# Will this change to a Trainium2 kernel pass its check?

The kernel runs 3 model parts in a row (beit, qwen317, starcoder3) on the 8 cores of one Trainium2 chip. It is written with Tile and Bass and kept as a source tree under src/, which a build step joins into one file. The check builds it, runs it in the instruction-level simulator with the race detector on, and compares the outputs with a reference. The source before the change passes.

## The change

~~~diff
--- a/src/common/exchange.py
+++ b/src/common/exchange.py
@@ -1,9 +1,11 @@
 def scatter(k, x, out, in_):
-    return k.nc.gpsimd.remote_dma_broadcast_einops(
+    k.nc.gpsimd.remote_dma_broadcast_einops(
         out, in_, remote_sem=k.s.got[x], local_sem=k.s.sent[x], rearrange="R (S p) m f -> S (R p) m f", sizes={"p": 16})
+    if x in k.s.went:
+        k.nc.gpsimd.sem_inc(k.s.went[x], 1)
 def gather(k, x, out, in_):
-    return k.nc.gpsimd.remote_dma_broadcast_einops(
+    k.nc.gpsimd.remote_dma_broadcast_einops(
         out, in_, remote_sem=k.s.got[x], local_sem=k.s.sent[x], repeat="R p m f -> S p m R f")
 def grant(k, c):
-    return k.nc.gpsimd.remote_sem_update_broadcast(remote_sem=k.s.credit[c], local_sem=k.s.credit_sent[c])
+    k.nc.gpsimd.remote_sem_update_broadcast(remote_sem=k.s.credit[c], local_sem=k.s.credit_sent[c])
 
--- a/src/common/sems.py
+++ b/src/common/sems.py
@@ -1,6 +1,7 @@
 from types import SimpleNamespace
 LOADS = 10
 EXCHANGES = 34
+WENT = (10, 15, 16)
 def take(tc):
     one = tc.alloc_semaphore
     many = lambda name, n: [one(f"{name}{i}") for i in range(n)]
@@ -18,6 +19,7 @@
         res=one("res"), res2=one("res2"),
         end=one("end"),
         got=many("got", EXCHANGES), sent=many("sent", EXCHANGES),
+        went={x: one(f"went{x}") for x in WENT},
         credit=many("credit", 1), credit_sent=many("credit_sent", 1),
     )
 
--- a/src/common/stream.py
+++ b/src/common/stream.py
@@ -13,6 +13,8 @@
             nc.sync.dma_start(dst, src).then_inc(ring[i % LOADS], 16)
             k.dmas = i + 1
         k.load[name] = (k.dmas - min(len(dmas), LOADS), k.dmas)
+def behind(k, x):
+    return (k.s.went[x], 1) if x in k.s.went else (k.s.sent[x], 16)
 def landed(k, eng, *names):
     for name in names:
         for i in range(*k.load[name]):
--- a/src/order/qwen.py
+++ b/src/order/qwen.py
@@ -79,7 +79,7 @@
     at = b_mlp.down(k, at._replace(w=beit_down), 2, 4, turned2, 30)
     nc.sync.wait_ge(*attention_done)
     up = [load for i, gate in enumerate((None, None, (s.pw, 2 * at.w))) for load in star.loads(k, i, gate)]
-    stream.issue(k, up, pauses={4: (s.sent[14], 16), 8: (s.sent[15], 16)})
+    stream.issue(k, up, pauses={4: stream.behind(k, 14), 8: stream.behind(k, 15)})
     norm.table(k)
     step[0] = q_tok.enter_finish(k, at, 1, 14)
     q_mlp.block(k, w + 2, w, 0, 1, 0, 13)
@@ -92,7 +92,7 @@
         q_mlp.block(k, w, w, 1, 0, h, 14)
     nc.sync.wait_ge(s.pw, 2 * w + 2)
     down = [load for i, gate in enumerate((None, None, None, (s.pw, 2 * w + 4))) for load in star.loads(k, 3 + i, gate)]
-    stream.issue(k, down, pauses={3: (s.sent[16], 16), 12: (s.sent[18], 16)})
+    stream.issue(k, down, pauses={6: stream.behind(k, 16), 12: stream.behind(k, 18)})
     q_mlp.block(k, w + 1, w, 1, 1, 0, 14)
     norm.table(k)
     n = at.n
--- a/src/order/start.py
+++ b/src/order/start.py
@@ -25,5 +25,5 @@
     stream.issue(k, qwen.loads(k, ("o", "gate0")), 3)
     nc.sync.wait_ge(s.cp, 12)
     stream.issue(k, qwen.loads(k, ("gate1", "up0", "up1", "down0", "down1"), (s.sent[7], 16)),
-                 pauses={4: (s.sent[8], 16), 7: (s.sent[9], 16), 11: (s.sent[10], 16), 15: (s.sent[13], 16)})
+                 pauses={4: stream.behind(k, 8), 7: stream.behind(k, 9), 11: stream.behind(k, 10), 15: stream.behind(k, 13)})
 
~~~

## Review

The change replaces some waits on sent semaphores with waits on new went semaphores that gpsimd increments right after queuing a scatter. src/order/qwen.py holds two of the three changed pause sites; src/order/start.py line 28 holds pauses on sent 8, 9, 10, 13. This read asks what the lines of src/order/qwen.py issue from the sync wait on attention_done onwards.

~~~text
$ cat -n src/order/qwen.py | sed -n '80,108p'
80	    nc.sync.wait_ge(*attention_done)
81	    up = [load for i, gate in enumerate((None, None, (s.pw, 2 * at.w))) for load in star.loads(k, i, gate)]
82	    stream.issue(k, up, pauses={4: (s.sent[14], 16), 8: (s.sent[15], 16)})
83	    norm.table(k)
84	    step[0] = q_tok.enter_finish(k, at, 1, 14)
85	    q_mlp.block(k, w + 2, w, 0, 1, 0, 13)
86	    q_mlp.block(k, w + 2, w, 0, 1, 1, 13, turn(0, w + 2))
87	    w = w + 1
88	    at = q_mlp.down(k, step[0]._replace(w=w + 2), 0, w + 1, turned[0], 10)
89	    q_attn.send(k, 15, 0, (at.w - 2, at.w - 1))
90	    w = at.w
91	    for h in range(2):
92	        q_mlp.block(k, w, w, 1, 0, h, 14)
93	    nc.sync.wait_ge(s.pw, 2 * w + 2)
94	    down = [load for i, gate in enumerate((None, None, None, (s.pw, 2 * w + 4))) for load in star.loads(k, 3 + i, gate)]
95	    stream.issue(k, down, pauses={3: (s.sent[16], 16), 12: (s.sent[18], 16)})
96	    q_mlp.block(k, w + 1, w, 1, 1, 0, 14)
97	    norm.table(k)
98	    n = at.n
99	    step[0] = s_tok.arrive_sum(k, q_tok.leave(k, at, 0, 15), 0, n)
100	    first = turn(1, w + 1)
101	    def center():
102	        first()
103	        step[0] = s_tok.arrive_center(k, step[0], 0)
104	    q_mlp.block(k, w + 1, w, 1, 1, 1, 14, center)
105	    step[0] = s_tok.arrive_finish(k, step[0], 0, 17)
106	    at = q_mlp.down(k, step[0]._replace(w=w + 2), 1, w + 1, turned[1], 11)
107	    q_attn.send(k, 16, 1, (at.w - 2, at.w - 1))
108	    return at, beit_down
~~~

Lines 80 to 108 showed pauses on sent 14, 15, 16 and 18, with load gates on pw; the diff moves the pause on 16 from index 3 to 6. This read asks how src/common/stream.py turns pauses, gates and rings into sync waits.

~~~text
$ cat -n src/common/stream.py | sed -n '1,26p'
1	from src.common.sems import LOADS
2	def issue(k, loads, depth=LOADS, pauses={}):
3	    nc, ring, base = k.nc, k.s.ld, k.dmas
4	    for name, dmas, gate in loads:
5	        if gate is not None:
6	            nc.sync.wait_ge(*gate)
7	        for dst, src in dmas:
8	            i = k.dmas
9	            if i - base in pauses:
10	                nc.sync.wait_ge(*pauses[i - base])
11	            if i >= depth:
12	                nc.sync.wait_ge(ring[(i - depth) % LOADS], 16 * ((i - depth) // LOADS + 1))
13	            nc.sync.dma_start(dst, src).then_inc(ring[i % LOADS], 16)
14	            k.dmas = i + 1
15	        k.load[name] = (k.dmas - min(len(dmas), LOADS), k.dmas)
16	def landed(k, eng, *names):
17	    for name in names:
18	        for i in range(*k.load[name]):
19	            eng.wait_ge(k.s.ld[i % LOADS], 16 * (i // LOADS + 1))
20	def by_features(dst, w, h, n=1):
21	    rows = w.rearrange("(h p j) n -> h p j n", p=128, j=8)
22	    return [(dst[:, j:j + n, :], rows[h, :, j:j + n, :]) for j in range(0, 8, n)]
23	def by_rows(dst, w, block, to=None):
24	    part = lambda b: slice(1024 * b, 1024 * b + 1024)
25	    rows = w.rearrange("(c p) n -> c p n", p=128)
26	    return [(dst[:, c, part(block if to is None else to)], rows[c, :, part(block)]) for c in range(rows.shape[0])]
~~~

src/common/stream.py places each pause as a sync wait_ge ahead of the numbered DMA. This grep asks where in src/ the semaphore lists sent, got and credit, and the functions scatter, gather and grant, appear.

~~~text
$ grep -rnE 'exchange\.|s\.sent|s\.got|credit|EXCHANGES' src
src/starcoder3/tokens.py:24:    exchange.gather(k, x, spread((t.shall0, t.shall1)[m][:]), t.shs[:, own, :].rearrange("p (m t) c -> p m (t c)", t=16))
src/starcoder3/tokens.py:31:            nc.tensor.wait_ge(s.got[x_in], 16)
src/starcoder3/mlp.py:13:        nc.tensor.wait_ge(s.got[x], 16)
src/starcoder3/mlp.py:37:        exchange.scatter(k, x, t.sgot[:, m:m + 1, piece], t.spart[:, m:m + 1, piece])
src/qwen317/tokens.py:18:    exchange.gather(k, x, spread(t.qz[:])[:, m:m + 1], t.qzs[:, own, :].rearrange("p (m t) c -> p m (t c)", t=16))
src/qwen317/tokens.py:24:    nc.tensor.wait_ge(s.got[x], 16)
src/qwen317/tokens.py:36:    exchange.gather(k, x, spread(t.qhall[:])[:, m:m + 1], t.qhs[:, own, :].rearrange("p (m t) c -> p m (t c)", t=16))
src/qwen317/tokens.py:41:    nc.tensor.wait_ge(s.got[x_in], 16)
src/qwen317/mlp.py:12:        nc.tensor.wait_ge(s.got[x], 16)
src/qwen317/mlp.py:42:                     lambda c, cols: t.qdown_w[:, c, base + cols.start:base + cols.stop], 6, part(k, m)[:, base:base + 1024], ((s.sent[sent], 16),),
src/qwen317/attention.py:62:    exchange.scatter(k, x, k.t.qgot[:, m:m + 1, :], part(k, m)[:].unsqueeze(1))
src/qwen317/qkv.py:9:    nc.tensor.wait_ge(s.got[x], 16)
src/schedule.py:16:        done |= {(k.s.got[24], 16): [getattr(t, n)[:] for n in star_plan.UNDER_OUT]}
src/schedule.py:17:        done |= {(k.s.got[19 + i], first.LANDED): [k.y[i][:, :]] for i in range(2)}
src/schedule.py:18:        done |= {(k.s.got[x], 2 * first.LANDED): [getattr(t, f"sout{i}")[:]] for i, (_, _, x) in enumerate(star_plan.PIECES)}
src/schedule.py:36:    for x in range(sems.EXCHANGES):
src/schedule.py:37:        nc.gpsimd.wait_ge(s.sent[x], first.SENT if x in (19, 20) else 16)
src/schedule.py:38:    nc.gpsimd.wait_ge(s.credit_sent[0], 16)
src/common/first.py:19:            g.remote_dma(place(rank), source, remote_sem=s.got[x], local_sem=s.sent[x], pid=first.pnc, routing_id=arm.pa.rid, dma_engine_mask=ENGINES)
src/common/first.py:21:                g.sem_inc(s.got[x], LANDED)
src/common/exchange.py:3:        out, in_, remote_sem=k.s.got[x], local_sem=k.s.sent[x], rearrange="R (S p) m f -> S (R p) m f", sizes={"p": 16})
src/common/exchange.py:6:        out, in_, remote_sem=k.s.got[x], local_sem=k.s.sent[x], repeat="R p m f -> S p m R f")
src/common/exchange.py:8:    return k.nc.gpsimd.remote_sem_update_broadcast(remote_sem=k.s.credit[c], local_sem=k.s.credit_sent[c])
src/common/sems.py:3:EXCHANGES = 34
src/common/sems.py:20:        got=many("got", EXCHANGES), sent=many("sent", EXCHANGES),
src/common/sems.py:21:        credit=many("credit", 1), credit_sent=many("credit_sent", 1),
src/order/qwen.py:34:            eng.wait_ge(s.sent[x], 16)
src/order/qwen.py:82:    stream.issue(k, up, pauses={4: (s.sent[14], 16), 8: (s.sent[15], 16)})
src/order/qwen.py:95:    stream.issue(k, down, pauses={3: (s.sent[16], 16), 12: (s.sent[18], 16)})
src/order/start.py:27:    stream.issue(k, qwen.loads(k, ("gate1", "up0", "up1", "down0", "down1"), (s.sent[7], 16)),
src/order/start.py:28:                 pauses={4: (s.sent[8], 16), 7: (s.sent[9], 16), 11: (s.sent[10], 16), 15: (s.sent[13], 16)})
src/order/star.py:55:            eng.wait_ge(s.sent[x], 16)
src/order/star.py:86:    nc.gpsimd.wait_ge(s.sent[26], 16)
src/order/front.py:12:    exchange.grant(k, 0)
src/order/front.py:15:    nc.gpsimd.wait_ge(s.credit[0], 16)
src/beit/mlp.py:17:        nc.tensor.wait_ge(k.s.got[x], 16)
src/beit/mlp.py:29:    exchange.gather(k, x, tiles_of(k, "bhall", tiles).rearrange("p (m r t) c -> p m r (t c)", r=8, t=16),
src/beit/mlp.py:33:    nc.tensor.wait_ge(s.got[x], 16)
src/beit/mlp.py:53:                 tiles_of(k, "bpart", (m,))[:, 0, :], ((k.s.sent[sent], 16),), halves)
src/beit/mlp.py:58:    exchange.scatter(k, x, tiles_of(k, "bgot" if tiles[0] >= 3 else "blate", tiles), tiles_of(k, "bpart", tiles))
(42 lines in all)
~~~

The grep gave uses of sent as a wait in src/schedule.py, the mlp files of beit and qwen317, src/order/qwen.py, src/order/start.py and src/order/star.py. This read asks what src/schedule.py declares and waits for at the end.

~~~text
$ cat -n src/schedule.py | sed -n '1,40p'
1	from types import SimpleNamespace
2	from src.beit import plan as beit_plan
3	from src.common import arena, consts, first, sems
4	from src.common.types import BF, F32
5	from src.order import front, qwen, star, start
6	from src.qwen317 import plan as qwen_plan
7	from src.starcoder3 import plan as star_plan
8	def run(tc, ins, outs):
9	    nc = tc.nc
10	    base = -(-nc.sbuf_base // 32) * 32
11	    with nc.sbuf_tensor("arena", [128, arena.SBUF // 2], BF), nc.psum_tensor("psum", [128, 4096], F32) as psum:
12	        t = arena.place(nc, base, consts.ROWS + beit_plan.ROWS + qwen_plan.ROWS + star_plan.ROWS)
13	        k = SimpleNamespace(tc=tc, nc=nc, ins=ins, outs=outs, s=sems.take(tc), t=t, psum=psum, load={}, dmas=0)
14	        k.y = [nc.dram_tensor(f"y{i}", list(outs[i].shape), BF) for i in range(2)]
15	        done = {(k.s.end, 4): [v[:] for n, v in vars(t).items() if n[:4] != "sout" and n not in star_plan.UNDER_OUT] + [psum[:, :]]}
16	        done |= {(k.s.got[24], 16): [getattr(t, n)[:] for n in star_plan.UNDER_OUT]}
17	        done |= {(k.s.got[19 + i], first.LANDED): [k.y[i][:, :]] for i in range(2)}
18	        done |= {(k.s.got[x], 2 * first.LANDED): [getattr(t, f"sout{i}")[:]] for i, (_, _, x) in enumerate(star_plan.PIECES)}
19	        with tc.tile_critical(name="layers", done=done):
20	            start.begin(k)
21	            at = front.attention(k)
22	            at, *turned = front.handover(k, at)
23	            at, *before = qwen.attention(k, at, *turned)
24	            at, beit_down = qwen.mlp(k, at, *before)
25	            star.mlp(k, at, beit_down)
26	            finish(k)
27	        with tc.If(nc.sync.partition_id() == 0):
28	            for i in (1, 0):
29	                nc.sync.dma_start(outs[i][:, :], k.y[i][:, :])
30	            for i, (a, b, _) in enumerate(star_plan.PIECES):
31	                for c in range(a, b):
32	                    row, col = 128 * (c // 3), 1024 * (c % 3)
33	                    nc.sync.dma_start(outs[2][row:row + 128, col:col + 1024].rearrange("t (h f) -> t h f", h=2), getattr(t, f"sout{i}")[:, :, c - a, :])
34	def finish(k):
35	    nc, s = k.nc, k.s
36	    for x in range(sems.EXCHANGES):
37	        nc.gpsimd.wait_ge(s.sent[x], first.SENT if x in (19, 20) else 16)
38	    nc.gpsimd.wait_ge(s.credit_sent[0], 16)
39	    for eng in (nc.tensor, nc.scalar, nc.vector, nc.gpsimd):
40	        eng.drain().then_inc(s.end, 1)
~~~

src/schedule.py line 19 wraps all phases in one tile_critical, and lines 36 to 37 wait on each sent, so sent 10, 15, 16 remain waited for. Hazards opened: star weights landing early over live tiles, went increments running before data leaves, and blocked sync. This read asks where src/common/arena.py places memory.

~~~text
$ cat -n src/common/arena.py | sed -n '1,28p'
1	from types import SimpleNamespace
2	from src.common.types import BF, F32
3	SBUF = 212_640
4	FIXED, BEIT_W, ACTS, QWEN_W = 0, 18_432, 43_008, 113_664
5	def stack(offset, born, dies, *items):
6	    rows = []
7	    for name, shape, dtype in items:
8	        size = 4 if dtype is F32 else 2
9	        for d in shape[1:]:
10	            size *= d
11	        rows.append((name, shape, dtype, offset, -(-size // 32) * 32, born, dies))
12	        offset += -(-size // 32) * 32
13	    return rows
14	def check(rows):
15	    for i, (name, _, _, at, size, born, dies) in enumerate(rows):
16	        assert at + size <= SBUF, (name, at + size)
17	        for other, _, _, at2, size2, born2, dies2 in rows[:i]:
18	            assert name != other and (at + size <= at2 or at2 + size2 <= at or dies < born2 or dies2 < born), (name, other)
19	def place(nc, base, rows):
20	    check(rows)
21	    return SimpleNamespace(**{name: nc.alloc_sbuf_tensor_at(name, shape, dtype, offset=base + at) for name, shape, dtype, at, *_ in rows})
22	def wide(k, w):
23	    return k.psum[:, w % 2 * 1024:w % 2 * 1024 + 1024]
24	def narrow(k, n):
25	    b = 4 + n % 4
26	    return k.psum[:, b * 512:b * 512 + 512]
27	def narrow16(k, n):
28	    return narrow(k, n).bitcast(BF)
~~~

src/common/arena.py places tiles by fixed offset and lets lifetimes of rows disjoint by phase share bytes. This read asks which star tiles the down loads write, at what offsets, and in what order.

~~~text
$ cat -n src/starcoder3/plan.py | sed -n '1,37p'
1	from src.common import arena
2	from src.common.arena import stack
3	from src.common.stream import by_features, by_rows
4	from src.common.types import BF, F32
5	A, Q = arena.ACTS, arena.QWEN_W
6	ROWS = [
7	    *stack(14_848, 0, 9, ("srow", [1, 768], BF)),
8	    *stack(17_664, 0, 9, ("pick", [33, 32], BF)),
9	    *stack(Q, 4, 7, ("sup0_w", [128, 16, 768], BF)),
10	    *stack(arena.BEIT_W + 12_288, 5, 7, ("sup1_w", [128, 8, 768], BF)),
11	    *stack(Q + 24_576, 6, 7, *((f"sdown{i}_w", [128, 6, 1024], BF) for i in range(3))),
12	    *stack(A + 10_240, 5, 6, ("shall0", [128, 128, 24], BF)),
13	    *stack(Q + 89_088, 6, 7, ("shall1", [128, 128, 24], BF)),
14	    *stack(A + 37_376, 5, 7, ("sx", [128, 32, 24], F32), ("shs", [128, 32, 24], BF)),
15	    *stack(Q + 86_016, 6, 7, ("shr", [128, 2, 768], BF)),
16	    *stack(A, 7, 7, ("spart", [128, 2, 3072], BF)),
17	    *stack(Q + 61_440, 6, 7, ("shidt", [128, 2, 768], BF)),
18	    *stack(A + 42_752, 7, 7, ("srows", [80, 6, 512], BF)),
19	    *stack(Q + 73_728, 7, 7, ("sgot", [128, 2, 3072], BF)),
20	    *stack(arena.BEIT_W, 7, 7, *((f"sout{i}", [128, 2, n, 512], BF) for i, n in enumerate((2, 1, 1, 1, 1)))),
21	]
22	PIECES = ((0, 2, 27), (2, 3, 28), (3, 4, 29), (4, 5, 32), (5, 6, 33))
23	UNDER_OUT = ("qact", "qhr", "qhidt", "qn", "qsw", "qv", "qkt", "qp", "bqkv_w", "bo_w", "bup_w", "bdown_w", "sup1_w")
24	def loads(k, part, gate):
25	    up, t = k.ins["starcoder3_w_up"], k.t
26	    if part < 2:
27	        chunks = [d for h in range(2) for d in by_features(t.sup0_w[:, 8 * h:8 * h + 8, :], up, h, 2)]
28	        yield f"sup{part}", (chunks[:5], chunks[5:])[part], gate
29	    elif part == 2:
30	        yield "sup2", by_features(t.sup1_w, up, 2, 2), gate
31	        yield "sbias", [(t.qrows[32:33, :], k.ins["starcoder3_b_down"][:].unsqueeze(0))], None
32	    else:
33	        i = max(0, part - 4)
34	        rows = by_rows(getattr(t, f"sdown{i}_w"), k.ins["starcoder3_w_down"], i, 0)
35	        yield f"sdown{i}" if part > 3 else "sdown", (rows[:3], rows[3:], rows, rows)[part - 3], gate
36	def up_weight(k, j, cols):
37	    return k.t.sup0_w[:, j, cols] if j < 16 else k.t.sup1_w[:, j - 16, cols]
~~~

In src/starcoder3/plan.py, rows 0 to 2 of sdown0_w are part 3, rows 3 to 5 part 4, sdown1_w part 5 and sdown2_w part 6, from offset QWEN_W + 24576; so pause 3 falls ahead of part 4, and 6 ahead of part 5. This read asks which qwen tiles share those bytes.

~~~text
$ cat -n src/qwen317/plan.py | sed -n '1,55p'
1	from src.common import arena
2	from src.common.arena import stack
3	from src.common.stream import by_features, by_rows
4	from src.common.types import BF, F32
5	VECTORS = ("qwen317_g_a", "qwen317_g_m", "starcoder3_g_m", "starcoder3_b_m")
6	STARTS = (0, 16, 32, 56, 80)
7	A = arena.ACTS
8	ROWS = [
9	    *stack(4_160, 0, 9, ("qvec", [128, 80], BF), ("qvecf", [128, 80], F32), ("qms", [128, 2, 3], F32), ("qy", [128, 32, 16], BF)),
10	    *stack(arena.QWEN_W, 0, 3, ("qq_w", [128, 16, 256], BF), ("qkv_w", [128, 2, 16, 128], BF), ("qo_w", [128, 2, 2048], BF)),
11	    *stack(arena.QWEN_W + 24_576, 0, 5, ("qgu_w", [128, 2, 16, 768], BF)),
12	    *stack(arena.QWEN_W + 73_728, 1, 5, ("qdown_w", [128, 6, 2048], BF)),
13	    *stack(arena.BEIT_W, 3, 3, ("qn", [128, 3, 128], F32), ("qsw", [128, 3, 128], F32), ("qv", [128, 3, 128], F32),
14	           ("qkt", [128, 3, 256], BF), ("qp", [128, 4, 256], BF)),
15	    *stack(A, 3, 3, ("qrot", [128, 2, 384], BF), ("qval", [128, 2, 128], BF), ("qpts", [128, 2, 512], BF), ("qmix", [128, 2, 256], BF)),
16	    *stack(arena.QWEN_W + 93_184, 0, 0, ("qgs", [128, 2, 2, 128], F32)),
17	    *stack(A + 62_720, 0, 3, ("qcg", [128, 2, 3, 128], F32), ("qsg", [128, 2, 3, 128], F32), ("qcs", [128, 2, 2, 64], BF), ("qg", [128, 2, 128], BF)),
18	    *stack(A + 62_720, 5, 9, ("qrows", [33, 3072], BF)),
19	    *stack(6_144, 2, 3, ("qz", [128, 256, 8], BF)),
20	    *stack(A + 42_752, 4, 5, ("qhall", [128, 256, 16], BF)),
21	    *stack(A + 50_944, 2, 5, ("qhs", [128, 32, 16], BF), ("qzs", [128, 32, 8], BF)),
22	    *stack(A + 52_480, 2, 6, ("qx", [128, 32, 16], F32)),
23	    *stack(A + 16_384, 3, 6, ("qgot", [128, 2, 2048], BF)),
24	    *stack(A + 30_720, 3, 6, ("qpart0", [128, 2048], BF)),
25	    *stack(A + 6_144, 3, 6, ("qpart1", [128, 2048], BF)),
26	    *stack(arena.BEIT_W, 5, 5, ("qact", [128, 2, 768], F32), ("qhr", [128, 2, 768], BF), ("qhidt", [128, 2, 768], BF)),
27	]
28	def loads(k, names, gate=None):
29	    t, w = k.t, lambda n: k.ins[f"qwen317_w_{n}"]
30	    for name in names:
31	        n, i = name.rstrip("01"), int(name[-1]) if name[-1] in "01" else 0
32	        if n in "qkv":
33	            dst, rows = {"q": (t.qq_w, 4), "k": (t.qkv_w[:, 0], 8), "v": (t.qkv_w[:, 1], 8)}[n]
34	            dmas = [d for h in range(2) for d in by_features(dst[:, 8 * h:8 * h + 8, :], w(n), h, rows)]
35	        elif n == "o":
36	            dmas = by_rows(t.qo_w, w(n), 0) + by_rows(t.qo_w, w(n), 1)
37	        elif n == "down":
38	            dmas = by_rows(t.qdown_w, w(n), i)
39	        else:
40	            dmas = by_features(t.qgu_w[:, ("gate", "up").index(n), 8 * i:8 * i + 8, :], w(n), i, 2)
41	        yield f"qw{name}", dmas, gate
42	        gate = None
43	def small(k, eng):
44	    ins, t, sem = k.ins, k.t, k.s.vec2
45	    for i, n in enumerate(("cos", "sin")):
46	        eng.dma_start(t.qcs[:, i], ins[f"qwen317_{n}"].rearrange("(m t) d -> t m d", t=128)).then_inc(sem, 16)
47	    for i, n in enumerate(("g_qn", "g_kn")):
48	        eng.dma_start(t.qg[:, i], ins[f"qwen317_{n}"][:].unsqueeze(0).to_broadcast([128, 128])).then_inc(sem, 16)
49	def weights(k, c):
50	    return k.t.qq_w[:, c, :], k.t.qkv_w[:, :, c, :]
51	def vec(k, name):
52	    i = VECTORS.index(name)
53	    return k.t.qvecf[:, STARTS[i]:STARTS[i + 1]]
54	def part(k, m):
55	    return (k.t.qpart0, k.t.qpart1)[m]
~~~

In src/qwen317/plan.py qgu_w starts at QWEN_W + 24576 and dies at phase 5; qpart1 lies at ACTS + 6144 and star's spart, from ACTS, covers it. Possible hazard: spart writes may need the order after scatter 16's read of qpart1. This read asks what the sent waits at src/order/star.py 55 cover.

~~~text
$ cat -n src/order/star.py | sed -n '1,80p'
1	from src.beit import mlp as b_mlp
2	from src.beit.config import REST
3	from src.common import first, norm
4	from src.common.evac import by_act, by_dve
5	from src.common.rows import rows
6	from src.common.stream import landed
7	from src.qwen317 import tokens as q_tok
8	from src.starcoder3 import mlp as s_mlp, tokens as s_tok
9	def mlp(k, at, beit_down):
10	    nc, s, t = k.nc, k.s, k.t
11	    step, turned = [at], []
12	    def turn(m, made):
13	        def stage():
14	            turned.append(step[0].n)
15	            step[0] = s_mlp.turn(k, step[0], m, made, 0)
16	        return stage
17	    def rest(m, made):
18	        def stage():
19	            n = step[0].n
20	            step[0] = s_mlp.turn(k, step[0], m, made, 1)
21	            nc.tensor.wait_ge(s.fn[n % 4], n // 4 + 1)
22	        return stage
23	    def enter():
24	        n = step[0].n
25	        y1_done.append((s.fn[n % 4], n // 4 + 1))
26	        step[0] = s_tok.arrive_sum(k, q_tok.leave(k, step[0], 1, 16), 1, n)
27	    def center():
28	        step[0] = s_tok.arrive_center(k, step[0], 1)
29	    def finish():
30	        step[0] = s_tok.arrive_finish(k, step[0], 1, 18)
31	        b_mlp.table(k)
32	    def up0():
33	        w = step[0].w
34	        s_mlp.block(k, w, 0, 0, 17, {16: enter, 22: center})
35	        norm.table(k)
36	        s_mlp.block(k, w, 0, 1, 17, {6: turn(0, w), 11: finish})
37	        step[0] = step[0]._replace(w=w + 1)
38	        return w
39	    def down(m, i, x, **more):
40	        w = step[0].w
41	        s_mlp.down(k, step[0], m, i, turned[m], x, **more)
42	        step[0] = step[0]._replace(w=w + 1)
43	    def leave(m, i, x):
44	        step[0], gate = s_tok.leave(k, step[0], m, i, x)
45	        gates.append(gate)
46	    def all_rows(y, out, ready, copies):
47	        n = step[0].n
48	        step[0] = rows(k, step[0], y, out, ready, copies)
49	        return [(s.fn[q % 4], q // 4 + 1) for q in range(n, step[0].n)]
50	    y1_done, gates = [], []
51	    b_mlp.table(k)
52	    made = up0()
53	    for eng in (nc.scalar, nc.vector):
54	        for x in (15, 16):
55	            eng.wait_ge(s.sent[x], 16)
56	    b_mlp.send(k, 12, REST, [beit_down])
57	    down(0, 0, 21, between=rest(0, made))
58	    y1 = all_rows(t.qy[:], t.qrows[:32, :2048], y1_done[0], (by_act, by_dve))
59	    nc.scalar.wait_ge(*y1[0])
60	    nc.scalar.copy(t.qrows[:32, 2048:], t.qrows[:32, :1024]).then_inc(s.res2, 1)
61	    for gate in y1:
62	        nc.gpsimd.wait_ge(*gate)
63	    first.send(k, [((), 20, first.rows_of(k.y[1]), t.qrows[:32, :2048])])
64	    down(0, 1, 22)
65	    made = step[0].w
66	    step[0] = step[0]._replace(w=made + 1)
67	    s_mlp.block(k, made, 1, 0, 18)
68	    step[0] = b_mlp.leave(k, step[0], (12,), REST, 0)
69	    s_mlp.block(k, made, 1, 1, 18, {12: turn(1, made)})
70	    y0 = all_rows(t.by[:], t.brows[:], (s.nd, step[0].dve), (by_dve,))
71	    first.send(k, [(y0, 19, first.rows_of(k.y[0]), t.brows[:])])
72	    down(0, 2, 23)
73	    nc.tensor.wait_ge(*y1[1])
74	    nc.tensor.wait_ge(s.res2, 1)
75	    landed(k, nc.tensor, "sbias")
76	    leave(0, 0, 21)
77	    leave(0, 1, 22)
78	    first.send(k, s_tok.piece(k, 0, gates))
79	    down(1, 0, 24, between=rest(1, made))
80	    down(1, 1, 25)
~~~

Lines 53 to 55 of src/order/star.py make scalar and vector wait on sent 15 and 16 ahead of the down calls at 57 onwards, but up0 at line 52 runs earlier. Another hazard is the number of semaphores. This read asks how many src/common/sems.py already takes.

~~~text
$ cat -n src/common/sems.py | sed -n '1,22p'
1	from types import SimpleNamespace
2	LOADS = 10
3	EXCHANGES = 34
4	def take(tc):
5	    one = tc.alloc_semaphore
6	    many = lambda name, n: [one(f"{name}{i}") for i in range(n)]
7	    return SimpleNamespace(
8	        pw=one("pw"), pn=one("pn"),
9	        fw=many("fw", 2), fn=many("fn", 4),
10	        ld=many("ld", LOADS),
11	        vec=one("vec"), vec2=one("vec2"), own=one("own"),
12	        cp=one("cp"), cd=one("cd"),
13	        bs=one("bs"), bm=one("bm"), br=one("br"), bx=one("bx"),
14	        sx=one("sx"), sr=one("sr"), sp=one("sp"), sd=one("sd"),
15	        nd=one("nd"), na=one("na"),
16	        rd=one("rd"), ra=one("ra"),
17	        ga=one("ga"), gd=one("gd"),
18	        res=one("res"), res2=one("res2"),
19	        end=one("end"),
20	        got=many("got", EXCHANGES), sent=many("sent", EXCHANGES),
21	        credit=many("credit", 1), credit_sent=many("credit_sent", 1),
22	    )
~~~

src/common/sems.py holds the names, with EXCHANGES at 34 for both got and sent. The change adds three. The moved pause leaves sdown0_w rows 3 to 5 on the pw wait of src/order/qwen.py line 93 and the ring waits. This read asks which qgu_w halves pw at 2w+2 has covered, and who writes qpart.

~~~text
$ cat -n src/qwen317/mlp.py | sed -n '1,44p'
1	from src.common import project
2	from src.common.arena import wide
3	from src.common.matmul import accumulate, accumulate_begin
4	from src.common.stream import landed
5	from src.common.types import AF, OP
6	from src.qwen317.plan import part
7	def block(k, w, w_gate, m, i, h, x, between=None):
8	    nc, s, t = k.nc, k.s, k.t
9	    a, b = (0, 512, 768)[h:h + 2]
10	    bank, cols = wide(k, w)[:, a:b], slice(a, b)
11	    if h == 0:
12	        nc.tensor.wait_ge(s.got[x], 16)
13	        landed(k, nc.tensor, *(("qwgate0", "qwgate1"), ("qwup0", "qwup1"))[i])
14	        nc.tensor.wait_ge(s.fw[w % 2], 2 * (w // 2))
15	    left, right = lambda j: t.qhall[:, m * 128:m * 128 + 128, j], lambda j: t.qgu_w[:, i, j, cols]
16	    if between is not None:
17	        accumulate_begin(k, bank, left, right, 8)
18	        between()
19	    accumulate(k, bank, left, right, 16, first=8 * (between is not None)).then_inc(s.pw, 1)
20	    if i == 0:
21	        nc.scalar.wait_ge(s.pw, 2 * w + 1 + h)
22	        nc.scalar.activation(t.qact[:, m, cols], bank, AF.Silu).then_inc(s.fw[w % 2], 1)
23	    else:
24	        nc.vector.wait_ge(s.fw[w_gate % 2], 2 * (w_gate // 2) + 2)
25	        nc.vector.wait_ge(s.pw, 2 * w + 1 + h)
26	        nc.vector.tensor_tensor(t.qhr[:, m, cols], t.qact[:, m, cols], bank, op=OP.mult).then_inc(s.fw[w % 2], 1)
27	def turn(k, at, m, made, piece):
28	    project.turn(k, at.n, k.t.qhr[:, m, :], (range(4), range(4, 6))[piece], k.t.qhidt[:, m, :], (k.s.fw[made % 2], 2 * (made // 2) + 1 + piece))
29	    return at._replace(n=at.n + 1)
30	def down(k, at, m, made, turned, sent):
31	    nc, s, t = k.nc, k.s, k.t
32	    step = [at]
33	    def rest():
34	        n = step[0].n
35	        step[0] = turn(k, step[0], m, made, 1)
36	        nc.tensor.wait_ge(s.fn[n % 4], n // 4 + 1)
37	    nc.tensor.wait_ge(s.fn[turned % 4], turned // 4 + 1)
38	    for i in range(2):
39	        base = 1024 * i
40	        landed(k, nc.tensor, f"qwdown{i}")
41	        project.down(k, at.w + i, lambda c: t.qhidt[:, m, c * 128:c * 128 + 128],
42	                     lambda c, cols: t.qdown_w[:, c, base + cols.start:base + cols.stop], 6, part(k, m)[:, base:base + 1024], ((s.sent[sent], 16),),
43	                     early=4 * (i == 0), between=rest)
44	    return step[0]._replace(w=at.w + 2)
~~~

block reads qgu_w gate in both column halves, each adding 1 to pw on tensor, so with w from src/order/qwen.py line 90 the gate half is read at 2w+2; sdown0_w rows 3 to 5 lie in it. This read asks which engine takes the sent gate before rewriting qpart.

~~~text
$ cat -n src/common/project.py | sed -n '1,22p'
1	from src.common.arena import narrow16, wide
2	from src.common.evac import by_act, by_dve
3	from src.common.matmul import accumulate, accumulate_begin, flip
4	def turn(k, n, rows, blocks, out, ready, copy=by_dve):
5	    k.nc.tensor.wait_ge(*ready)
6	    flip(k, n, rows, blocks)
7	    copy(k, out[:, 128 * blocks[0]:128 * blocks[-1] + 128], narrow16(k, n)[:, :128 * len(blocks)], (k.s.pn, n + 1), k.s.fn[n % 4])
8	def down(k, w, left, right, n, out, after=(), halves=(0, 1), early=0, between=None):
9	    nc, s = k.nc, k.s
10	    part = lambda h: slice(512 * h, 512 * h + 512)
11	    if 0 in halves:
12	        nc.tensor.wait_ge(s.fw[w % 2], 2 * (w // 2))
13	    if early:
14	        for h in halves:
15	            accumulate_begin(k, wide(k, w)[:, part(h)], left, lambda c: right(c, part(h)), early)
16	        between()
17	    for h in halves:
18	        cols = part(h)
19	        accumulate(k, wide(k, w)[:, cols], left, lambda c: right(c, cols), n, first=early).then_inc(s.pw, 1)
20	        for gate in after:
21	            (nc.scalar if h else nc.vector).wait_ge(*gate)
22	        (by_act if h else by_dve)(k, out[:, cols], wide(k, w)[:, cols], (s.pw, 2 * w + 1 + h), s.fw[w % 2])
~~~

Lines 20 to 22 of src/common/project.py make vector or scalar wait on the gate before rewriting a half, which covers qpart and sent 10 for the rewrite before scatter 15. The lost order is the DMA's read of qpart0 and qpart1. This read asks which waits stand before the spart writes in src/starcoder3/mlp.py.

~~~text
$ cat -n src/starcoder3/mlp.py | sed -n '1,38p'
1	from src.common import exchange, project
2	from src.common.arena import wide
3	from src.common.matmul import accumulate, accumulate_begin
4	from src.common.stream import landed
5	from src.common.types import AF
6	from src.starcoder3.config import CHUNKS
7	from src.starcoder3.plan import up_weight
8	def block(k, w, m, h, x, between={}):
9	    nc, s, t = k.nc, k.s, k.t
10	    a, b = (0, 512, 768)[h:h + 2]
11	    bank, cols = wide(k, w)[:, a:b], slice(a, b)
12	    if h == 0:
13	        nc.tensor.wait_ge(s.got[x], 16)
14	        landed(k, nc.tensor, "sup0", "sup1", "sup2")
15	        nc.tensor.wait_ge(s.fw[w % 2], 2 * (w // 2))
16	    left, right, first = lambda j: (t.shall0, t.shall1)[m][:, :, j], lambda j: up_weight(k, j, cols), 0
17	    for j in sorted(between):
18	        accumulate_begin(k, bank, left, right, j, first)
19	        between[j]()
20	        first = j
21	    accumulate(k, bank, left, right, CHUNKS, t.srow[:, cols], first).then_inc(s.pw, 1)
22	    nc.scalar.wait_ge(s.pw, 2 * w + 1 + h)
23	    nc.scalar.activation(t.shr[:, m, cols], bank, AF.Gelu_apprx_tanh).then_inc(s.fw[w % 2], 1)
24	def turn(k, at, m, made, piece):
25	    project.turn(k, at.n, k.t.shr[:, m, :], (range(4), range(4, 6))[piece], k.t.shidt[:, m, :], (k.s.fw[made % 2], 2 * (made // 2) + 1 + piece))
26	    return at._replace(n=at.n + 1)
27	def down(k, at, m, i, turned, x, halves=(0, 1), between=None):
28	    nc, s, t, w = k.nc, k.s, k.t, at.w
29	    weight, piece = getattr(t, f"sdown{i}_w"), slice(1024 * i, 1024 * i + 1024)
30	    if 0 in halves:
31	        landed(k, nc.tensor, *(("sdown", "sdown0") if i == 0 else (f"sdown{i}",)))
32	        nc.tensor.wait_ge(s.fn[turned % 4], turned // 4 + 1)
33	    project.down(k, w, lambda c: t.shidt[:, m, c * 128:c * 128 + 128], lambda c, cols: weight[:, c, cols], 6,
34	                 t.spart[:, m, piece], halves=halves, early=4 * (between is not None), between=between)
35	    if 1 in halves:
36	        nc.gpsimd.wait_ge(s.fw[w % 2], 2 * (w // 2) + 2)
37	        exchange.scatter(k, x, t.sgot[:, m:m + 1, piece], t.spart[:, m:m + 1, piece])
38	    return at._replace(w=w + (1 in halves))
~~~

Lines 33 to 34 of src/starcoder3/mlp.py write spart through project.down, on vector and scalar after their waits on sent 15 and 16, which closes that overwrite. The room for three more semaphores stays unread. The other hazards met lines that decide them. The question for this run is whether the changed kernel builds, stays free of races and matches the reference.

## Verdict

1. Sync waits for scatters 10, 15, 16 now end when gpsimd has queued the scatter (went), not when its data has left (sent). The pause on 16 moves from load 3 to 6.
2. What is lost is the order after the scatter's read of qpart0 or qpart1. src/order/star.py 53 to 55 makes scalar and vector wait on sent 15 and 16 before spart, which covers qpart1, is written (src/starcoder3/mlp.py 33). The qpart0 rewrite waits on sent 10 (src/qwen317/mlp.py 42, src/common/project.py 20 to 22).
3. The loads do not touch qpart: they write from QWEN_W, BEIT_W + 12288 and qrows at ACTS + 62720 (both plan files).
4. Loads 3 to 5 write sdown0_w rows 3 to 5, inside the gate half of qgu_w. src/order/qwen.py 93 waits for pw 2w + 2, which both gate halves of block reach (src/qwen317/mlp.py 19). sdown2_w, over the up half, keeps 2w + 4.
5. Blocking: went follows the scatter on gpsimd through src/qwen317/attention.py 62, and no wait moves earlier.
6. went is raised once per scatter, with one waiter each.
7. Open: the semaphore range was not read; 40 single and ring names + 2 x 34 + 2 = 110 become 113. A refusal is the risk that weighs most.

Forecast: passes.

## The check

~~~text
tile_stack_beit_qwen317_starcoder3.py: 40 modules, 1506 lines
Relative error of output 0 in the simulator: 3.348e-03
Relative error of output 1 in the simulator: 4.889e-03
Relative error of output 2 in the simulator: 5.458e-03
1 passed
~~~

## What the pass rests on

The run passed, so the room for semaphores was enough, which the lines read had left open. The moved pause leaves sdown0_w rows 3 to 5 on the pw wait at src/order/qwen.py line 93. The question is whether one count less there lets the loads meet the second gate read.

The pw wait at 2w + 2 in src/order/qwen.py line 93 holds the sdown0_w loads until tensor has read both column halves of the gate part of qgu_w, part of whose bytes those loads overwrite. With the pause on scatter 16 moved to load 6, nothing else orders rows 3 to 5 after that read. At 2w + 1 the first half has been read and the second half, columns 512 to 768, has not, so the DMA writes and the matmul reads are unordered and the race detector should stop the run.

~~~diff
--- a/src/order/qwen.py
+++ b/src/order/qwen.py
@@ -90,7 +90,7 @@
     w = at.w
     for h in range(2):
         q_mlp.block(k, w, w, 1, 0, h, 14)
-    nc.sync.wait_ge(s.pw, 2 * w + 2)
+    nc.sync.wait_ge(s.pw, 2 * w + 1)
     down = [load for i, gate in enumerate((None, None, None, (s.pw, 2 * w + 4))) for load in star.loads(k, 3 + i, gate)]
     stream.issue(k, down, pauses={6: stream.behind(k, 16), 12: stream.behind(k, 18)})
     q_mlp.block(k, w + 1, w, 1, 1, 0, 14)
~~~

Data race: the race detector likely reports a RaceCondition between a sync DMA write into sdown0_w and a tensor matmul read of qgu_w in the second column half of the gate block for m = 1.

~~~text
tile_stack_beit_qwen317_starcoder3.py: 40 modules, 1506 lines
E   concourse.bass_interp.WorkerRaceCondition: Worker process crashed during simulation: 1 (exit code 1), 3 (exit code 1), 4 (exit code 1), 5 (exit code 1), 7 (exit code 1), 8 (exit code 1)
E   Worker 1 raised bass_rust.RaceCondition: Single-core race (core 0)
E   WRITE(timed_kernel/sdown0_w_184) without proper synchronization with prior op READ(timed_kernel/qgu_w_152) which is PE instruction #709, but this WRITE is only synchronized with PE instructions through #708. The current op is SDMA packets on HWDGE queue of SP (qSPDynamicHW) engines 0,1,2,3,4,5,6,7,8,9,10,11,12,13,14,15 (#72 on engine 0).
E   Prior Instruction I-2249 :  PE Matmult out=[dt.float32@psum_set+1536:[[4096, 128], [1, 256]]] in=[dt.bfloat16@timed_kernel/qgu_w_152_set+512:[[24576, 128], [1, 256]], dt.bfloat16@timed_kernel/qhall_170_set+2048:[[4096, 128], [16, 128]]] start_tensor_calc=True stop_tensor_calc=False tile_size=(128, 128) tile_position=(0, 0)  layer=timed_kernel
E   Current Instruction I-2269 :  SP DMACopy wait:S[ld2]>=112 out=[dt.bfloat16@timed_kernel/sdown0_w_184_set:[[6144, 128], [1, 1024]]] in=[dt.bfloat16@starcoder3_w_down_set:[[3072, 128], [1, 1024]]] queue=qSPDynamicHW mode=Copy oob_is_err=True cce_op=AluOpType.bypass single_packet=False ant_dge_precooked=True  update:S[ld2]+=16 layer=timed_kernel
E   Prior READ AP: PhysicalAccessPattern(ap=[[24576, 128], [1, 256]], offset=512, dtype=dt.bfloat16, dynamic_ap_info=None, memref='timed_kernel/qgu_w_152', memsetref='timed_kernel/qgu_w_152_set', shape_register=None, bass_ap=None)
E   Current WRITE AP: PhysicalAccessPattern(ap=[[6144, 128], [1, 1024]], offset=0, dtype=dt.bfloat16, dynamic_ap_info=None, memref='timed_kernel/sdown0_w_184', memsetref='timed_kernel/sdown0_w_184_set', shape_register=None, bass_ap=None)
E   Shadow view of prior READ:1055
E   Shadow view of current WRITE:1178
E   Prior Instruction Traceback:
E     File "test_sim_stack_beit_qwen317_starcoder3.py", line 1161, in test_tile_stack_beit_qwen317_starcoder3
E       _rtest()
E     File "test_sim_stack_beit_qwen317_starcoder3.py", line 867, in test_tile_stack_beit_qwen317_starcoder3
E       _ret = tile_stack_beit_qwen317_starcoder3_kernel(tc, ins, outs)
E     File "src/main.py:14, in tile_stack_beit_qwen317_starcoder3_kernel
E       schedule__run(tc, ins, outs)
E     File "src/schedule.py:24, in schedule__run
E       at, beit_down = order_qwen__mlp(k, at, *before)
E     File "src/order/qwen.py:92, in order_qwen__mlp
E       qwen317_mlp__block(k, w, w, 1, 0, h, 14)
E     File "src/qwen317/mlp.py:19, in qwen317_mlp__block
E       common_matmul__accumulate(k, bank, left, right, 16, first=8 * (between is not None)).then_inc(s.pw, 1)
E     File "src/common/matmul.py:5, in common_matmul__accumulate
E       last = nc.tensor.matmul(out, left(j), right(j), start=j == 0, stop=j == n - 1 and row is None)
E   Current Instruction Traceback:
E     File "test_sim_stack_beit_qwen317_starcoder3.py", line 1161, in test_tile_stack_beit_qwen317_starcoder3
E       _rtest()
E     File "test_sim_stack_beit_qwen317_starcoder3.py", line 867, in test_tile_stack_beit_qwen317_starcoder3
E       _ret = tile_stack_beit_qwen317_starcoder3_kernel(tc, ins, outs)
E     File "src/main.py:14, in tile_stack_beit_qwen317_starcoder3_kernel
E       schedule__run(tc, ins, outs)
E     File "src/schedule.py:24, in schedule__run
E       at, beit_down = order_qwen__mlp(k, at, *before)
E     File "src/order/qwen.py:95, in order_qwen__mlp
E       common_stream__issue(k, down, pauses={6: common_stream__behind(k, 16), 12: common_stream__behind(k, 18)})
E     File "src/common/stream.py:13, in common_stream__issue
E       nc.sync.dma_start(dst, src).then_inc(ring[i % common_sems__LOADS], 16)
E   caused by RuntimeError: in instruction I-2269: OpDebugInfo(OpDebugInfoData { op_name: None, tensorizer_id: None, filename: Some("tile_stack_beit_qwen317_starcoder3.py"), lineno: Some(81), bass_funcname: Some("common_stream__issue"), kernel_name: Some("test_tile_stack_beit_qwen317_starcoder3:timed_kernel"), 
E   (The other workers' errors are in this exception's `raised`, and on stderr.)
1 failed
~~~

## Why

In src/order/qwen.py the pause on scatter 16 moves from load 3 to load 6, while line 93 still makes sync wait for pw 2w + 2, reached when tensor has read both column halves of the qgu_w gate for m = 1; sdown0_w lies over part of those bytes. With 2w + 1, worker 1 raised RaceCondition: the sdown0_w write was ordered through PE instruction 708, the read of qgu_w was 709. That write was row 0, ahead of the pause before the change too, so the run isolates neither rows 3 to 5 nor the switch from sent to went. Scalar and vector still wait on sent 15 and 16 in src/order/star.py.

The sdown0_w loads passed behind a pw count covering both gate halves; the first of them raced when the count covered one.

Read before the verdict: src/order/qwen.py:80-108, src/common/stream.py:1-26, src/schedule.py:1-40, src/common/arena.py:1-28, src/starcoder3/plan.py:1-37, src/qwen317/plan.py:1-55, src/order/star.py:1-80, src/common/sems.py:1-22, src/qwen317/mlp.py:1-44, src/common/project.py:1-22, src/starcoder3/mlp.py:1-38.
